# Will this change to a Trainium2 kernel pass its check?

The kernel runs 3 model parts in a row (bitnet, griffin, tinyllama) on the 8 cores of one Trainium2 chip. It is written with Tile and Bass and kept as a source tree under src/, which a build step joins into one file. The check builds it, runs it in the instruction-level simulator with the race detector on, and compares the outputs with a reference. The source before the change passes.

## The change

~~~diff
--- a/src/bitnet/norm_in.py
+++ b/src/bitnet/norm_in.py
@@ -39,7 +39,7 @@
     nc.vector.tensor_scalar(ar.sb("b_sinq")[64:], ar.sb("b_sinq")[64:], -1.0, None, ALU.mult)
 def residual(k):
     nc, ar = k.nc, k.ar
-    turns = Turns(nc, ar, "b_tables")
+    turns = Turns(nc, ar, "b_s")
     out = ar.sb("b_xres")
     for j in range(2):
         ps = turns.bank((P, T))
--- a/src/schedule.py
+++ b/src/schedule.py
@@ -55,12 +55,12 @@
     *second, rotate_second = qkv.queries(k, 1)
     weave.add(second)
     weave.rest()
-    norm_in.residual(k)
     weave.add(qkv.queries(k, 2))
     qkv.pick(k)
     weave.fill(2)
     qkv.turn_keys(k)
     rotate_second()
+    norm_in.residual(k)
     k.cols.turn("rows1", "b_s")
     attend.run(k, weave)
     k.cols.turn("rows", "b_s")
~~~

## Review

Nothing has been printed yet apart from the change itself, which moves norm_in.residual behind rotate_second and gives its Turns the name b_s. What does the order of calls in src/schedule.py look like around the moved line, and which steps surround it?

~~~text
$ cat -n src/schedule.py | sed -n '1,80p'
1	from src.bitnet import attend, down, load, norm_in, out, qkv, up
2	from src.common import consts
3	from src.common.dims import ACT
4	from src.common.weave import Weave
5	from src.griffin import down as g_down
6	from src.griffin import enter, gates, proj, rates
7	from src.griffin import load as g_load
8	from src.griffin import out as g_out
9	from src.griffin import up as g_up
10	from src.tinyllama import attend as t_attend
11	from src.tinyllama import cache, tables
12	from src.tinyllama import enter as t_enter
13	from src.tinyllama import load as t_load
14	from src.tinyllama import out as t_out
15	from src.tinyllama import qkv as t_qkv
16	def start(k):
17	    nc, stream = k.nc, k.stream
18	    for engine in (nc.vector, nc.scalar):
19	        k.read_index(engine)
20	    nc.scalar.preload_act_table(ACT.Exp)
21	    consts.make(nc, k.ar)
22	    load.clear(k)
23	    load.gains_in(k)
24	    stream.run("b_x0", "b_x1", "b_x2r")
25	    stream.run("b_rope", queue="small")
26	    k.read_index(nc.sync, nc.gpsimd)
27	    consts.warm(nc, k.ar, "warm7", 30)
28	    stream.run("b_wkv", "b_wq", "b_wqx", "b_xown", "b_xownb", "b_xext")
29	    load.gains(k)
30	    stream.run("b_wo")
31	    attend.masks(k)
32	def later_columns(k):
33	    g_load.columns(k)
34	    t_load.columns(k)
35	    k.cols.load("rows", k.nc.sync)
36	def tables_of_all(k):
37	    rates.columns(k)
38	    proj.zero_pad(k)
39	    proj.tap_matrices(k)
40	    tables.rotation(k)
41	    tables.masks(k)
42	    tables.zero_queries(k)
43	def bitnet(k):
44	    start(k)
45	    k.cols.turn("rows0", "warm7")
46	    norm_in.stats(k)
47	    norm_in.turn_x(k)
48	    norm_in.rstd(k)
49	    qkv.kv(k)
50	    later_columns(k)
51	    k.stream.run("b_wox", "b_wgu0", "b_wgu1", after="kv")
52	    norm_in.rope_tables(k)
53	    weave = Weave()
54	    weave.add(qkv.queries(k, 0))
55	    *second, rotate_second = qkv.queries(k, 1)
56	    weave.add(second)
57	    weave.rest()
58	    norm_in.residual(k)
59	    weave.add(qkv.queries(k, 2))
60	    qkv.pick(k)
61	    weave.fill(2)
62	    qkv.turn_keys(k)
63	    rotate_second()
64	    k.cols.turn("rows1", "b_s")
65	    attend.run(k, weave)
66	    k.cols.turn("rows", "b_s")
67	    k.stream.fine = True
68	    k.stream.run("b_wgu2", after="mix")
69	    consts.warm(k.nc, k.ar, "warm7", 8)
70	    out.run(k)
71	    k.stream.run("b_wd", "b_wdt", "b_wdx", "b_wdtx", after="x2_1")
72	    up.pack_tails(k)
73	    consts.warm(k.nc, k.ar, "warm4", 6)
74	    up.run(k)
75	    k.stream.run("g_wu", "g_wy", "g_wr", "g_wi", "g_wo", after="hid_2")
76	    tables_of_all(k)
77	    down.run(k, enter.ready)
78	    k.nc.scalar.preload_act_table(ACT.Gelu_apprx_tanh)
79	def griffin(k):
80	    for h in range(2):
~~~

The order is queries 1, residual, queries 2 added to the weave, qkv.pick, fill, turn_keys, rotate_second, cols.turn on b_s, attend.run. What do residual and the other functions of norm_in.py read and write, and which tiles do they use?

~~~text
$ cat -n src/bitnet/norm_in.py | sed -n '1,70p'
1	from src.bitnet.config import CHUNKS, D, EPS, SCALE, T
2	from src.common.dims import ACT, ALU, BF, P, blocks
3	from src.common.matmul import Turns
4	from src.common.norms import columns_to_rows, rsqrt_mean
5	from src.common.pipeline import Pipeline, scale_rows
6	def x_rows(k, b):
7	    return k.ar.sb(("b_x0", "b_x1", "b_x2r")[b])
8	def turn_x(k):
9	    nc, ar = k.nc, k.ar
10	    xT, ident = ar.sb("b_xT"), ar.sb("ident")
11	    def work(c, ps):
12	        for b, (a, m) in enumerate(blocks(T)):
13	            last = nc.tensor.matmul(ps[:, a : a + m], x_rows(k, b)[:, c * P : c * P + P], ident[:m, :m], start=True, stop=True)
14	        return last
15	    def leave(engine, c, ps):
16	        return scale_rows(nc, engine, xT[:, c, :], ps[:], k.cols.col("b_ga", c), ACT.Copy)
17	    ps = [ar.bank("b_x", i, (P, T), k.f32) for i in range(4)]
18	    tiles = [xT, ident, ar.sb("cols"), *(x_rows(k, b) for b in range(3))]
19	    Pipeline(k, "x").run(CHUNKS, ps, work, leave, lambda c: c > 4 and c % 2 == 1, tiles)
20	def stats(k):
21	    st, junk = k.ar.sb("b_stat"), k.ar.sb("b_junk")
22	    for b, (_, m) in enumerate(blocks(T)):
23	        k.nc.scalar.activation(junk[:m, b, :], x_rows(k, b)[:], ACT.Square, accum_out=st[:m, b : b + 1])
24	def rstd(k):
25	    st = k.ar.sb("b_stat")
26	    rsqrt_mean(k.nc, k.ar, st[:, 3:6], st[:, 0:3], T, D, EPS)
27	def rope_tables(k):
28	    nc, ar = k.nc, k.ar
29	    rows = ar.bank("b_stat", 0, (P, T), k.f32)
30	    columns_to_rows(nc, ar, rows, ar.sb("b_stat")[:, 3:6], T)
31	    rstd = ar.sb("b_rstd")
32	    nc.vector.tensor_scalar(rstd[:], rows[:], SCALE, None, ALU.mult)
33	    for i, name in enumerate(("b_cosq", "b_sinq")):
34	        ps = ar.bank("b_tables", i, (P, T), BF)
35	        for h in range(2):
36	            for b, (a, m) in enumerate(blocks(T)):
37	                nc.tensor.transpose(ps[64 * h : 64 * h + 64, a : a + m], ar.sb("b_rope")[:m, i, b, :], ar.sb("ident")[:m, :m])
38	        nc.vector.tensor_tensor(ar.sb(name)[:], ps[:], rstd[:], ALU.mult)
39	    nc.vector.tensor_scalar(ar.sb("b_sinq")[64:], ar.sb("b_sinq")[64:], -1.0, None, ALU.mult)
40	def residual(k):
41	    nc, ar = k.nc, k.ar
42	    turns = Turns(nc, ar, "b_tables")
43	    out = ar.sb("b_xres")
44	    for j in range(2):
45	        ps = turns.bank((P, T))
46	        for b, (a, m) in enumerate(blocks(T)):
47	            rows = ar.sb("b_xown")[:, b, :] if b < 2 else ar.sb("b_xownb")[:]
48	            turns.turn(ps[:, a : a + m], rows[:, j * P : (j + 1) * P])
49	        turns.leave(out[:, j * T : (j + 1) * T], ps[:])
50	    ps = turns.bank((P, 160))
51	    for b in range(2):
52	        turns.turn(ps[:, 80 * b : 80 * b + 80], ar.sb("b_xext")[:, b, :])
53	    turns.leave(out[:, 2 * T :], ps[:])
~~~

The lines of src/schedule.py show where residual stands but not its tiles. Where in src/ are b_s, b_tables, b_xres, b_xown and Turns named?

~~~text
$ grep -rnE '"b_s"|b_tables|b_xres|b_xown|Turns|"b_s[^i]' src
src/griffin/down.py:2:from src.common.matmul import Sum, Turns
src/griffin/down.py:29:    ps = Turns(k.nc, ar, "g_rows").bank((P, 2 * P))
src/schedule.py:28:    stream.run("b_wkv", "b_wq", "b_wqx", "b_xown", "b_xownb", "b_xext")
src/schedule.py:64:    k.cols.turn("rows1", "b_s")
src/schedule.py:66:    k.cols.turn("rows", "b_s")
src/common/matmul.py:13:class Turns:
src/tinyllama/cache.py:1:from src.common.matmul import Turns
src/tinyllama/cache.py:6:    turns = Turns(k.nc, ar, "t_cache")
src/tinyllama/attend.py:2:from src.common.matmul import Turns
src/tinyllama/attend.py:24:    turns = Turns(nc, ar, "t_turn", rb)
src/bitnet/down.py:4:from src.common.matmul import Sum, Turns
src/bitnet/down.py:27:    turns = Turns(nc, ar, "b_rows")
src/bitnet/norm_in.py:3:from src.common.matmul import Turns
src/bitnet/norm_in.py:21:    st, junk = k.ar.sb("b_stat"), k.ar.sb("b_junk")
src/bitnet/norm_in.py:25:    st = k.ar.sb("b_stat")
src/bitnet/norm_in.py:29:    rows = ar.bank("b_stat", 0, (P, T), k.f32)
src/bitnet/norm_in.py:30:    columns_to_rows(nc, ar, rows, ar.sb("b_stat")[:, 3:6], T)
src/bitnet/norm_in.py:34:        ps = ar.bank("b_tables", i, (P, T), BF)
src/bitnet/norm_in.py:42:    turns = Turns(nc, ar, "b_tables")
src/bitnet/norm_in.py:43:    out = ar.sb("b_xres")
src/bitnet/norm_in.py:47:            rows = ar.sb("b_xown")[:, b, :] if b < 2 else ar.sb("b_xownb")[:]
src/bitnet/plan.py:14:    Item("b_xown", (P, 2, 256), BF, LOAD, B_Q),
src/bitnet/plan.py:15:    Item("b_xownb", (64, 256), BF, LOAD, B_Q),
src/bitnet/plan.py:18:    Item("b_xres", (P, OWN), F32, B_IN, B_OUT),
src/bitnet/plan.py:19:    Item("b_stat", (P, 16), F32, LOAD, B_DOWN),
src/bitnet/plan.py:49:    Item("b_soft", (P, 4), F32, B_ATTN, B_ATTN, 6),
src/bitnet/plan.py:56:    Item("b_sq", (P, OWN), BF, B_OUT, B_OUT),
src/bitnet/plan.py:67:    "b_x": (0, 1, 2, 3), "b_stat": (4,), "b_tables": (5, 6), "b_kv": (6, 5, 0), "b_q": (6, 7, 5),
src/bitnet/plan.py:68:    "b_s": (0, 1), "b_turn": (2, 3), "b_mix": (4,),
src/bitnet/attend.py:26:        self.s = ar.bank("b_s", self.n, (P, T), k.f32)
src/bitnet/attend.py:32:        self.st, self.e = ar.next("b_soft"), ar.next("b_p")
src/bitnet/load.py:44:    "b_xown": lambda k, t: [(t[:], k.ins["bitnet_x"][:256, own(k)].rearrange("(b p) n -> p b n", p=P))],
src/bitnet/load.py:45:    "b_xownb": lambda k, t: [(t[:], k.ins["bitnet_x"][256:T, own(k)])], "b_xext": x_extra,
src/bitnet/qkv.py:12:        nc.vector.tensor_scalar(own[:m, b, :], ps[:m], ar.sb("b_stat")[:m, 3 + b : 4 + b], None, ALU.mult)
src/bitnet/out.py:10:    x2, x2g, sq, res = (parts(ar.sb(n)) for n in ("b_x2", "b_x2g", "b_sq", "b_xres"))
src/bitnet/out.py:24:    part = ar.bank("b_stat", 0, (1, T + HALF_T), k.f32)
src/bitnet/out.py:41:    norms.rstd_sum(k.nc, ar, [ar.sb("ex_p0")[:, :T]], ar.sb("b_stat")[:, 6:9], T, D, EPS, "b_stat")
src/bitnet/out.py:43:    norms.rstd_spread(k.nc, k.ar, k.ar.sb("b_rstd2"), k.ar.sb("b_stat")[:, 6:9], T, "b_stat")
~~~

Src/bitnet/plan.py lines 67 and 68 put b_tables in banks 5 and 6 and b_s in banks 0 and 1, and lines 14 to 18 give b_xown the span LOAD to B_Q and b_xres B_IN to B_OUT. Hazards to follow: banks 0 and 1 against b_x, b_kv and b_s, b_xown bytes after B_Q, the b_xres wait. Which items share those spans?

~~~text
$ cat -n src/bitnet/plan.py | sed -n '1,80p'
1	from src.bitnet.config import CHUNKS, D, FF_BLOCKS, FF_OWN, FF_TAIL, HALF_T, KV_OWN, OWN, T
2	from src.common.arena import Item
3	from src.common.dims import BF, CORES, F32, P
4	from src.common.stages import B_ATTN, B_DOWN, B_IN, B_KV, B_OUT, B_Q, B_UP, G_OUT, LOAD, T_OUT
5	ITEMS = [
6	    Item("b_x0", (P, D), BF, LOAD, B_IN),
7	    Item("b_x1", (P, D), BF, LOAD, B_IN),
8	    Item("b_x2r", (64, D), BF, LOAD, B_IN),
9	    Item("b_junk", (P, 3, D), BF, B_IN, B_IN),
10	    Item("b_wkv", (P, CHUNKS, 2, KV_OWN), BF, LOAD, B_KV),
11	    Item("b_kvrow", (P, 3, 2 * KV_OWN), BF, LOAD, B_Q),
12	    Item("b_kall", (P, 3, 640), BF, B_Q, B_Q),
13	    Item("b_vall", (P, 3, 640), BF, B_Q, B_Q),
14	    Item("b_xown", (P, 2, 256), BF, LOAD, B_Q),
15	    Item("b_xownb", (64, 256), BF, LOAD, B_Q),
16	    Item("b_xext", (80, 2, P), BF, LOAD, B_Q),
17	    Item("b_xT", (P, CHUNKS, T), BF, B_IN, B_ATTN),
18	    Item("b_xres", (P, OWN), F32, B_IN, B_OUT),
19	    Item("b_stat", (P, 16), F32, LOAD, B_DOWN),
20	    Item("b_rope", (P, 2, 3, 64), BF, LOAD, B_Q),
21	    Item("b_rstd", (P, T), F32, B_IN, B_Q),
22	    Item("b_cosq", (P, T), F32, B_IN, B_ATTN),
23	    Item("b_sinq", (P, T), F32, B_IN, B_ATTN),
24	    Item("b_turn", (P, T), F32, B_Q, B_ATTN, 4),
25	    Item("b_wq", (P, CHUNKS, 256), BF, LOAD, B_Q),
26	    Item("b_wqx", (P, CHUNKS, P), BF, LOAD, B_ATTN),
27	    Item("b_wo", (P, CHUNKS, 256), BF, LOAD, B_OUT),
28	    Item("b_wox", (P, CHUNKS, P), BF, LOAD, B_OUT),
29	    Item("b_wgu0", (P, 8, 2 * FF_OWN), BF, LOAD, B_UP),
30	    Item("b_wgu1", (P, 8, 2 * FF_OWN), BF, LOAD, B_UP),
31	    Item("b_wgu2", (P, 4, 2 * FF_OWN), BF, LOAD, B_UP),
32	    Item("b_wgut", (P, CHUNKS, P), BF, B_OUT, B_UP),
33	    Item("b_wd", (P, CORES, FF_BLOCKS, 256), BF, B_Q, B_DOWN),
34	    Item("b_wdx", (P, CORES, FF_BLOCKS, P), BF, B_OUT, B_DOWN),
35	    Item("b_wdt", (FF_TAIL, CORES, 256), BF, B_Q, B_DOWN),
36	    Item("b_wdtx", (FF_TAIL, CORES, P), BF, B_OUT, B_DOWN),
37	    Item("b_krow", (P, 3, 2, P), BF, B_Q, B_Q),
38	    Item("b_krot", (P, 3, 2, P), BF, B_Q, B_Q),
39	    Item("b_ktmp", (P, 4, 3, 2, 64), BF, B_Q, B_Q),
40	    Item("b_kT", (P, 2, T), BF, B_Q, B_ATTN),
41	    Item("b_v", (P, 3, 2, P), BF, B_Q, B_ATTN),
42	    Item("b_qT", (P, 3, T), BF, B_Q, B_ATTN),
43	    Item("b_q2", (P, T), F32, B_ATTN, B_ATTN),
44	    Item("b_qx", (P, HALF_T), BF, B_Q, B_ATTN),
45	    Item("b_masks", (80, 2, 2, T), BF, LOAD, B_IN),
46	    Item("b_maskx", (80, 2, T), BF, LOAD, B_ATTN),
47	    Item("b_p", (P, T), BF, B_ATTN, B_ATTN, 6),
48	    Item("b_pT", (P, 3, P), BF, B_ATTN, B_ATTN, 3),
49	    Item("b_soft", (P, 4), F32, B_ATTN, B_ATTN, 6),
50	    Item("b_mix", (P, OWN), BF, B_ATTN, B_OUT),
51	    Item("b_mixh", (P, CHUNKS, HALF_T), BF, B_OUT, B_OUT),
52	    Item("b_hidh", (P, FF_BLOCKS, CORES, HALF_T), BF, B_DOWN, B_DOWN),
53	    Item("b_hidth", (FF_TAIL, CORES, HALF_T), BF, B_DOWN, B_DOWN),
54	    Item("b_x2", (P, OWN), F32, B_OUT, B_DOWN),
55	    Item("b_x2g", (P, OWN), BF, B_OUT, B_UP),
56	    Item("b_sq", (P, OWN), BF, B_OUT, B_OUT),
57	    Item("b_part", (1, T), F32, B_OUT, B_UP),
58	    Item("b_rstd2", (P, T), F32, B_UP, B_UP),
59	    Item("b_act", (P, 3, T), F32, B_UP, B_UP, 2),
60	    Item("b_hid", (P, FF_BLOCKS, T), BF, B_UP, B_DOWN),
61	    Item("b_hidt", (FF_TAIL, T), BF, B_UP, B_DOWN),
62	    Item("b_y", (P, OWN), BF, B_DOWN, G_OUT),
63	    Item("b_yrow", (P, 3, 256), BF, B_DOWN, T_OUT),
64	    Item("b_yrowx", (80, 2, P), BF, B_DOWN, T_OUT),
65	]
66	BANKS = {
67	    "b_x": (0, 1, 2, 3), "b_stat": (4,), "b_tables": (5, 6), "b_kv": (6, 5, 0), "b_q": (6, 7, 5),
68	    "b_s": (0, 1), "b_turn": (2, 3), "b_mix": (4,),
69	    "b_out": (6, 7, 5), "b_up": (0, 1, 2, 3), "b_tail": (5,), "b_down": (6, 7, 4), "b_rows": (4, 5),
70	}
~~~

The listing named Turns at src/common/matmul.py line 13 without its body. How does Turns choose its banks, what dtype do they have, and on which engine does leave run?

~~~text
$ cat -n src/common/matmul.py | sed -n '1,60p'
1	from src.common.dims import ACT, ALU, BF
2	class Sum:
3	    def __init__(self, nc, out, n):
4	        self.nc, self.out, self.n, self.done = nc, out, n, 0
5	    def add(self, pairs):
6	        for lhsT, rhs in pairs:
7	            self.nc.tensor.matmul(self.out, lhsT, rhs, start=self.done == 0, stop=self.done == self.n - 1)
8	            self.done += 1
9	        assert self.done <= self.n
10	        return self
11	def accumulate(nc, out, pairs):
12	    Sum(nc, out, len(pairs)).add(pairs)
13	class Turns:
14	    def __init__(self, nc, ar, banks, first=0):
15	        self.nc, self.ar, self.banks, self.n = nc, ar, banks, first - 1
16	    def bank(self, shape):
17	        self.n += 1
18	        return self.ar.bank(self.banks, self.n, shape, BF)
19	    def turn(self, out, block):
20	        m = block.shape[0]
21	        self.nc.tensor.transpose(out, block, self.ar.sb("ident")[:m, :m])
22	    def leave(self, out, ps, scale=None):
23	        if self.n % 2:
24	            if scale is None:
25	                self.nc.scalar.copy(out, ps)
26	            else:
27	                self.nc.scalar.activation(out, ps, ACT.Copy, scale=scale)
28	        elif scale is None:
29	            self.nc.vector.tensor_copy(out, ps)
30	        else:
31	            self.nc.vector.tensor_scalar(out, ps, scale, None, ALU.mult)
~~~

Turns asks for bank n and leaves even n on vector and odd n on scalar (src/common/matmul.py lines 17 to 29). How does src/common/arena.py hand out a bank or a tile, release the earlier holder, and overlay spans?

~~~text
$ cat -n src/common/arena.py | sed -n '1,80p'
1	from dataclasses import dataclass
2	from src.common.dims import row_bytes
3	SBUF_BYTES = 206 * 1024
4	BANK_BYTES = 2048
5	BANKS = 8
6	ALIGN = 64
7	@dataclass(frozen=True)
8	class Item:
9	    name: str
10	    shape: tuple
11	    dtype: object
12	    first: int
13	    last: int
14	    copies: int = 1
15	    def one(self):
16	        return -(-row_bytes(self.shape, self.dtype) // ALIGN) * ALIGN
17	    def bytes(self):
18	        return self.one() * self.copies
19	def pack(items):
20	    placed, offsets = [], {}
21	    for it in sorted(items, key=lambda i: (-i.bytes(), i.first, i.name)):
22	        live = sorted((o, o + n) for o, n, a, b in placed if a <= it.last and it.first <= b)
23	        at = 0
24	        for lo, hi in live:
25	            if lo - at >= it.bytes():
26	                break
27	            at = max(at, hi)
28	        assert at + it.bytes() <= SBUF_BYTES, f"arena: no room for {it.name} at {at}, {it.bytes()} bytes"
29	        assert it.name not in offsets, f"arena: {it.name} is listed twice"
30	        offsets[it.name] = at
31	        placed.append((at, it.bytes(), it.first, it.last))
32	    return offsets
33	class Arena:
34	    def __init__(self, tc, stack, items, banks):
35	        self.items = {it.name: it for it in items}
36	        self.offsets = pack(items)
37	        self.pool = stack.enter_context(tc.sbuf_pool(name="arena", bufs=1))
38	        self.banks = stack.enter_context(tc.psum_pool(name="banks", bufs=1))
39	        self.plan = banks
40	        self.tiles, self.turn, self.made = {}, {}, 0
41	    def _tile(self, it, copy):
42	        self.made += 1
43	        tag = f"{it.name}_{self.made}"
44	        return self.pool.tile(list(it.shape), it.dtype, name=tag, tag=tag, offset=self.offsets[it.name] + copy * it.one())
45	    def sb(self, name):
46	        if name not in self.tiles:
47	            self.tiles[name] = self._tile(self.items[name], 0)
48	        return self.tiles[name]
49	    def next(self, name):
50	        it = self.items[name]
51	        n = self.turn.get(name, 0)
52	        self.turn[name] = n + 1
53	        return self._tile(it, n % it.copies)
54	    def bank(self, name, i, shape, dtype):
55	        k = self.plan[name][i % len(self.plan[name])]
56	        assert k * BANK_BYTES + row_bytes(shape, dtype) <= BANKS * BANK_BYTES, shape
57	        self.made += 1
58	        tag = f"bank{k}_{self.made}"
59	        return self.banks.tile(list(shape), dtype, name=tag, tag=tag, offset=k * BANK_BYTES)
~~~

The earlier lines named qkv.py for kv, queries, pick and turn_keys but not their bodies. Which banks, tiles, engines and exchange waits do these functions use ahead of the new place of residual?

~~~text
$ cat -n src/bitnet/qkv.py | sed -n '1,80p'
1	from concourse import bass
2	from src.bitnet.blocks import mine
3	from src.bitnet.config import CHUNKS, KV_OWN, T
4	from src.common.dims import ALU, BF, P, blocks
5	from src.common.matmul import Sum, accumulate
6	def kv(k):
7	    nc, ar = k.nc, k.ar
8	    w, own = ar.sb("b_wkv"), ar.sb("b_kvrow")
9	    for b, (a, m) in enumerate(blocks(T)):
10	        ps = ar.bank("b_kv", b, (P, 2 * KV_OWN), k.f32)
11	        accumulate(nc, ps[:m], [(ar.sb("b_xT")[:, c, a : a + m], w[:, c].rearrange("p s n -> p (s n)")) for c in range(CHUNKS)])
12	        nc.vector.tensor_scalar(own[:m, b, :], ps[:m], ar.sb("b_stat")[:m, 3 + b : 4 + b], None, ALU.mult)
13	    k.marks["kv"] = k.ex.gather(k.ex.view("ex_b", 6 * KV_OWN), own[:].rearrange("p b n -> p (b n)"))
14	def pick(k):
15	    nc, ar = k.nc, k.ar
16	    got = k.ex.view("ex_b", 6 * KV_OWN).rearrange("p r (b s n) -> p b r s n", b=3, s=2)
17	    for s, (row, name, engine) in enumerate((("b_kall", "b_krow", nc.vector), ("b_vall", "b_v", nc.scalar))):
18	        every, t = ar.sb(row), ar.sb(name)
19	        copy = nc.scalar.copy if s else nc.vector.tensor_copy
20	        for b in range(3):
21	            copy(every[:, b].rearrange("p (r n) -> p r n", r=8), got[:, b, :, s, :])
22	        copy(t[:, :, 0, :], every[:, :, bass.ds(k.core(engine).pair * P, P)])
23	        copy(t[:, :, 1, :], every[:, :, 512:640])
24	def turn_keys(k):
25	    nc, ar = k.nc, k.ar
26	    row, out, tmp = (ar.sb(n) for n in ("b_krow", "b_krot", "b_ktmp"))
27	    lo, hi = row[:, :, :, :64], row[:, :, :, 64:]
28	    cos, sin = (ar.sb("b_rope")[:, i].unsqueeze(2).broadcast_to([P, 3, 2, 64]) for i in range(2))
29	    nc.vector.tensor_tensor(tmp[:, 0], hi, sin, ALU.mult)
30	    nc.vector.tensor_tensor(tmp[:, 1], lo, cos, ALU.mult)
31	    nc.vector.tensor_tensor(out[:, :, :, :64], tmp[:, 1], tmp[:, 0], ALU.subtract)
32	    nc.vector.tensor_tensor(tmp[:, 2], lo, sin, ALU.mult)
33	    nc.vector.tensor_tensor(tmp[:, 3], hi, cos, ALU.mult)
34	    nc.vector.tensor_tensor(out[:, :, :, 64:], tmp[:, 3], tmp[:, 2], ALU.add)
35	    for g in range(2):
36	        ps = ar.bank("b_turn", g, (P, T), BF)
37	        for b, (a, m) in enumerate(blocks(T)):
38	            nc.tensor.transpose(ps[:, a : a + m], out[:m, b, g, :], ar.sb("ident")[:m, :m])
39	        nc.scalar.copy(ar.sb("b_kT")[:, g, :], ps[:])
40	def rotate(k, engine, out, q, cos, sin):
41	    a, b = k.ar.next("b_turn"), k.ar.next("b_turn")
42	    engine.tensor_tensor(a[:], q[:], cos[:], ALU.mult)
43	    engine.tensor_tensor(b[:64], q[64:], sin[64:], ALU.mult)
44	    engine.tensor_tensor(b[64:], q[:64], sin[:64], ALU.mult)
45	    engine.tensor_tensor(out, a[:], b[:], ALU.add)
46	def queries(k, j):
47	    nc, ar = k.nc, k.ar
48	    ps = ar.bank("b_q", j, (P, T), k.f32)
49	    s = Sum(nc, ps[:], CHUNKS)
50	    w = ar.sb("b_wqx") if j == 2 else ar.sb("b_wq")[:, :, j * P : j * P + P]
51	    def piece(c):
52	        def go():
53	            s.add([(w[:, i, :], ar.sb("b_xT")[:, i, :]) for i in range(c, c + 4)])
54	        return go
55	    def leave():
56	        out = ar.sb("b_qT")[:, j, :]
57	        if j < 2:
58	            rotate(k, nc.vector, out, ps, ar.sb("b_cosq"), ar.sb("b_sinq"))
59	            return
60	        nc.scalar.copy(ar.sb("b_q2")[:], ps[:])
61	        rotate(k, nc.gpsimd, out, ar.sb("b_q2"), ar.sb("b_cosq"), ar.sb("b_sinq"))
62	        nc.gpsimd.tensor_copy(ar.sb("b_qx")[:], mine(k, out, nc.gpsimd))
63	    return [piece(c) for c in range(0, CHUNKS, 4)] + [lambda: None] * (j == 2) + [leave]
~~~

The lines of src/schedule.py call Weave but do not show it. How many pieces does fill run, and can the leave piece of queries 2 run before residual in its new place?

~~~text
$ cat -n src/common/weave.py | sed -n '1,50p'
1	class Weave:
2	    def __init__(self):
3	        self.todo = []
4	    def add(self, pieces):
5	        self.todo += pieces
6	    def fill(self, n=1):
7	        for piece in self.todo[:n]:
8	            piece()
9	        self.todo = self.todo[n:]
10	    def rest(self):
11	        self.fill(len(self.todo))
12	def in_steps(steps, n):
13	    for t in range(n + len(steps) - 1):
14	        for s, step in enumerate(steps):
15	            if 0 <= t - s < n:
16	                step(t - s)
~~~

Weave.fill(2) runs two pieces only, so the leave of queries 2 stays behind. Turn_x runs through Pipeline, which src/bitnet/norm_in.py line 19 gives the b_x banks 0 to 3. How does Pipeline synchronise its banks, and when does it end with respect to later users of banks 0 and 1?

~~~text
$ cat -n src/common/pipeline.py | sed -n '1,60p'
1	from src.common.dims import ALU
2	class Pipeline:
3	    def __init__(self, k, name):
4	        self.k = k
5	        self.sems = {e: k.tc.alloc_semaphore(f"{name}_{e}", fresh=True) for e in ("pe", "dve", "act")}
6	    def run(self, steps, ps, work, leave, by_act, tiles):
7	        nc, sems = self.k.nc, self.sems
8	        done = {"dve": 0, "act": 0}
9	        left = []
10	        counts = {"pe": steps, "act": sum(map(by_act, range(steps)))}
11	        counts["dve"] = steps - counts["act"]
12	        whole = [t[:] for t in (*ps, *tiles)]
13	        with self.k.tc.tile_critical(done={(sems[e], n): whole for e, n in counts.items() if n}):
14	            for i in range(steps):
15	                if i >= len(ps):
16	                    engine, count = left[i - len(ps)]
17	                    nc.tensor.wait_ge(sems[engine], count)
18	                work(i, ps[i % len(ps)]).then_inc(sems["pe"], 1)
19	                engine = "act" if by_act(i) else "dve"
20	                done[engine] += 1
21	                left.append((engine, done[engine]))
22	                (nc.scalar if by_act(i) else nc.vector).wait_ge(sems["pe"], i + 1)
23	                leave(engine, i, ps[i % len(ps)]).then_inc(sems[engine], 1)
24	def scale_rows(nc, engine, out, ps, column, copy):
25	    if engine == "act":
26	        return nc.scalar.activation(out, ps, copy, scale=column)
27	    return nc.vector.tensor_scalar(out, ps, column, None, ALU.mult)
28	class Chain:
29	    def __init__(self, k, name):
30	        self.k = k
31	        self.sems = {e: k.tc.alloc_semaphore(f"{name}_{e}", fresh=True) for e in ("dve", "act", "pool")}
32	    def run(self, tiles, body):
33	        nc, done = self.k.nc, {}
34	        engines, counts = {"dve": nc.vector, "act": nc.scalar, "pool": nc.gpsimd}, dict.fromkeys(self.sems, 0)
35	        def op(e, emit, *after):
36	            for other, n in after:
37	                engines[e].wait_ge(self.sems[other], n)
38	            emit(engines[e]).then_inc(self.sems[e], 1)
39	            counts[e] += 1
40	            return e, counts[e]
41	        with self.k.tc.tile_critical(done=done):
42	            body(op)
43	            done.update({(self.sems[e], n): [t[:] for t in tiles] for e, n in counts.items() if n})
~~~

Arena places its tiles at explicit offsets, and pack lets items share bytes when their spans do not meet. Which pages and lines of docs/ speak of an offset, an overlap, a release or the done argument?

~~~text
$ grep -rnE 'offset=|overlap|done=|fresh=|releas' docs
(library or docs, not printed)
~~~

The docs page 02-tile.md, at lines 48 to 61, treats tiles with offsets. What does the page say of first writes over overlapped tiles and of late reads?

~~~text
$ cat -n docs/trainium-docs/programming-models/02-tile.md | sed -n '25,95p'
(library or docs, not printed)
~~~

Docs say Tile adds a wait at the first write of a tile at an offset until earlier written tiles there had their last use. The lines of src/bitnet/out.py seen so far name b_xres. Where in out.run is b_xres read, and what follows it that the later write of b_xres could cross?

~~~text
$ cat -n src/bitnet/out.py | sed -n '1,50p'
1	from concourse import bass
2	from src.bitnet.blocks import PARTS, halved, moving, parts, three_blocks
3	from src.bitnet.blocks import mine as of_half
4	from src.bitnet.config import D, EPS, HALF_T, OWN, T
5	from src.common import norms
6	from src.common.dims import ACT, ALU, P
7	from src.common.matmul import Sum, accumulate
8	def run(k):
9	    nc, ar = k.nc, k.ar
10	    x2, x2g, sq, res = (parts(ar.sb(n)) for n in ("b_x2", "b_x2g", "b_sq", "b_xres"))
11	    every = k.ex.view("ex_a", OWN)
12	    acts, mine = moving(every), half_operands(k, every)
13	    landing = k.ex.view("ex_b", OWN)
14	    ps = [ar.bank("b_out", j, (P, T if j < 2 else HALF_T), k.f32) for j in range(3)]
15	    def leave(j):
16	        nc.vector.tensor_tensor(x2[j], ps[j][:], res[j], ALU.add)
17	        nc.vector.tensor_scalar(x2g[j], x2[j], k.cols.col("b_gm", j), None, ALU.mult)
18	        k.marks[f"x2_{j}"] = k.ex.gather(landing[:, :, PARTS[j]], x2g[j])
19	        nc.scalar.activation(sq[j], x2[j], ACT.Square)
20	    def pairs(j):
21	        w = ar.sb("b_wo")[:, :, j * P : j * P + P] if j < 2 else ar.sb("b_wox")
22	        return [[(w[:, c, :], a) for c, a in part] for part in (acts if j < 2 else mine)]
23	    three_blocks([Sum(nc, p[:], 20) for p in ps], pairs, leave)
24	    part = ar.bank("b_stat", 0, (1, T + HALF_T), k.f32)
25	    one = ar.sb("ones")[:, :1]
26	    accumulate(nc, part[:, :T], [(one, sq[j]) for j in range(2)])
27	    accumulate(nc, part[:, T:], [(one, sq[2])])
28	    nc.vector.tensor_copy(ar.sb("b_part")[:], part[:, :T])
29	    half = of_half(k, ar.sb("b_part"))
30	    nc.vector.tensor_tensor(half, half, part[:, T:], ALU.add)
31	    k.ex.stack(ar.sb("ex_p0")[:, :T], ar.sb("b_part")[:])
32	def half_operands(k, every):
33	    t = k.ar.sb("b_mixh")
34	    for j in range(2):
35	        halved(k, t[:, j:16:2, :], every[:, :, PARTS[j]])
36	    extra = every.rearrange("p (h q) f -> p h q f", h=2)[:, bass.ds(k.core(k.nc.vector).half, 1), :, PARTS[2]]
37	    k.nc.vector.tensor_copy(t[:, 16:, :], extra.squeeze(1))
38	    return [[(c, t[:, c, :]) for c in cs] for cs in (range(0, 16, 2), range(1, 16, 2), range(16, 20))]
39	def rstd_sum(k):
40	    ar = k.ar
41	    norms.rstd_sum(k.nc, ar, [ar.sb("ex_p0")[:, :T]], ar.sb("b_stat")[:, 6:9], T, D, EPS, "b_stat")
42	def rstd_spread(k):
43	    norms.rstd_spread(k.nc, k.ar, k.ar.sb("b_rstd2"), k.ar.sb("b_stat")[:, 6:9], T, "b_stat")
~~~

Out.run reads b_xres at line 16. Of the named hazards, banks, input bytes, b_xres and engine order, does any fire in the check?

## Verdict

1. The change moves residual (src/schedule.py) behind rotate_second and takes its PSUM tiles from b_s, banks 0, 1, 0, instead of b_tables, banks 5, 6, 5 (src/bitnet/plan.py 67-68).
2. Banks: queries 2 now starts before residual and holds bank 5, its leave still pending, as Weave.fill(2) runs two pieces. Residual avoids it through b_s. rotate_second reads bank 7. Earlier users of banks 0 and 1 are b_x and b_kv 2, which come before in the trace; cols.turn on b_s and the b_s bank of attend.py line 26 come after. arena.py 54-59 makes each use a separate tile at an offset, and 02-tile.md line 48 gives the first write its wait. Pipeline lists its banks in done.
3. Inputs: b_xown, b_xownb and b_xext live to B_Q (plan.py 14-16). Between the places, qkv.py writes b_kall, b_vall, b_krow, b_v, b_krot, b_ktmp, b_kT, b_qT and b_turn, each of which begins at B_Q, so pack keeps them apart.
4. Output: b_xres lives B_IN to B_OUT; out.py line 16 reads it later in the trace.
5. Engine order weighs most: vector and scalar now wait for the kv gather in pick first, likely. That gather sends b_kvrow, which residual does not write, so no cycle appears there. The inner code of Tile was not read.

Forecast: passes.

## The check

~~~text
tile_stack_bitnet_griffin_tinyllama.py: 45 modules, 1673 lines
Relative error of output 0 in the simulator: 5.188e-03
Relative error of output 1 in the simulator: 6.729e-03
Relative error of output 2 in the simulator: 6.802e-03
1 passed
~~~

## What the pass rests on

The check passed, with relative errors of at most 6.802e-03. The change rests on bank 5 being held by queries 2 from before residual until after it, hence on b_s. Which lines of 02-tile.md tell whether Tile waits, reorders or refuses when a new tile is written while an older one there still has traced users ahead?

~~~text
$ grep -rnE '[Dd]eadlock|slot|last use' docs/trainium-docs/programming-models/02-tile.md
(library or docs, not printed)
~~~

Line 206 says of a manual_schedule region that the compile stops with a deadlock when the pool slot wanted by one instruction is freed only by another written behind it on the same engine. Line 110 says that the default scheduler otherwise picks the order itself. Does src/ ask for a written order (manual_schedule), and where?

~~~text
$ grep -rnE 'manual_schedule|TileContext|priority' src
src/schedule.py:114:    with k.tc.manual_schedule():
~~~

Line 114 of src/schedule.py runs the kernel under manual_schedule, so each engine keeps its written order. Queries 2 holds bank 5 with its last pieces still unwritten at the new place of residual. Does giving residual its old banks b_tables, (5, 6), make it wait for a later instruction of its own engine?

The choice of b_s, banks 0 and 1, keeps residual off bank 5. Queries 2 takes bank 5 (b_q index 2), and weave.fill(2) writes two of its pieces before residual; the other matmuls and the scalar copy in leave come later, inside attend.run. With b_tables, the first transpose of residual needs bank 5, which is free after that copy, and the copy needs matmuls behind the transpose on the tensor engine. Under manual_schedule the order is fixed, so the build should find a cycle.

~~~diff
--- a/src/bitnet/norm_in.py
+++ b/src/bitnet/norm_in.py
@@ -39,7 +39,7 @@
     nc.vector.tensor_scalar(ar.sb("b_sinq")[64:], ar.sb("b_sinq")[64:], -1.0, None, ALU.mult)
 def residual(k):
     nc, ar = k.nc, k.ar
-    turns = Turns(nc, ar, "b_s")
+    turns = Turns(nc, ar, "b_tables")
     out = ar.sb("b_xres")
     for j in range(2):
         ps = turns.bank((P, T))
~~~

Deadlock at the build: Tile's scheduler stops with "Deadlock detected!", as the transpose of residual waits for a PSUM slot in bank 5 that later tensor matmuls and the scalar copy of queries 2 must free.

~~~text
tile_stack_bitnet_griffin_tinyllama.py: 45 modules, 1673 lines
E   concourse.bass_interp.DeadlockException: Deadlock detected!
E   Tile bank5_69_610 (needed by I-611, InstMatmult from src/common/matmul.py:21) is waiting for a slot of tag 'bank5_69' (without tag= or offset=, a tile's tag is its name) of pool 'banks' (bufs=1); live tiles on the bytes of that tag's free slots: bank5_56_561.
E   If tiles on the same bytes must be live at the same time, give one of them other bytes, for example with offset= or a larger ring window.
Core 0 deadlocked waiting for tile slot bank5_69_610 (space=PSUM, bytes=262144, tag=Some("bank5_69_banks_98")) in I-611
(cores stuck: [0]; every core's waits and its program are in check.log)
1 failed
~~~

## Why

In the changed src/schedule.py, weave.fill(2) emits two matmul pieces of queries 2 before residual. Its accumulator lies in bank 5 (b_q, index 2, in src/bitnet/plan.py). The remaining matmuls and the scalar copy that empties it are written behind residual, inside attend.run. The change passes with b_s, which gives residual banks 0 and 1. With only b_tables (banks 5 and 6) put back, residual's first transpose needed bank 5 ahead of those matmuls on the tensor engine, in the written order of manual_schedule. The build stopped: bank5_69_610, needed at src/common/matmul.py line 21, waited while bank5_56_561 was live. In these versions, residual on banks 5 and 6 held before the first pieces of queries 2 and failed between them and its leave, where residual on banks 0 and 1 held.

Read before the verdict: src/schedule.py:1-80, src/bitnet/norm_in.py:1-70, src/bitnet/plan.py:1-80, src/common/matmul.py:1-60, src/common/arena.py:1-80, src/bitnet/qkv.py:1-80, src/common/weave.py:1-50, src/common/pipeline.py:1-60, docs/trainium-docs/programming-models/02-tile.md:25-95, src/bitnet/out.py:1-50.
